# Will this change to a Trainium2 kernel pass its check?

The kernel runs 3 model parts in a row (falcon3, mt5d, qwen306) on the 8 cores of one Trainium2 chip. It is written with Tile and Bass and kept as a source tree under src/, which a build step joins into one file. The check builds it, runs it in the instruction-level simulator with the race detector on, and compares the outputs with a reference. The source before the change passes.

## The change

~~~diff
--- a/src/common/exchange.py
+++ b/src/common/exchange.py
@@ -1,5 +1,15 @@
+from concourse import mybir
+from concourse.libnrt import ArmIdentity, get_dma_mask_from_physical
+ARMS = 128
+def core_of(arm, rank):
+    first = int(arm) - int(arm) % 8
+    chip = [ArmIdentity(first + q, n=ARMS) for q in range(8)]
+    return next(a.pa for a in chip if a.logical % 8 == rank)
+def route(arm, source, target):
+    return get_dma_mask_from_physical(core_of(arm, source).phys, core_of(arm, target).phys)
 class Exchange:
     def __init__(self, k, sems, shared):
+        self.tc = k.tc
         self.block = k.tc.collective(replica_groups=[list(range(8))], sems=sems, shared_outs=shared)
         self.cc = self.block.__enter__()
         self.free = list(self.cc.sems)
@@ -11,6 +21,14 @@
         self.send(dst, src, block, repeat=pattern)
     def scatter(self, dst, src, pattern, block=False):
         self.send(dst, src, block, rearrange=pattern)
+    def to_first(self, dst, slot, src):
+        sem = self.free.pop(0)
+        for arm in self.tc.SwitchCoreId([mybir.EngineType.Pool], n=ARMS):
+            rank, target = arm.logical % 8, core_of(arm, 0)
+            self.cc.remote_dma(slot(rank), src, remote_sem=sem, pid=target.pnc, routing_id=target.rid,
+                               dma_engine_mask=route(arm, rank, 0))
+            if rank == 0:
+                self.cc.wait_inc(sem, sum(route(arm, r, 0).bit_count() for r in range(8)), acquire=[dst])
     def close(self):
         self.block.__exit__(None, None, None)
 
--- a/src/falcon3/reduce.py
+++ b/src/falcon3/reduce.py
@@ -27,7 +27,7 @@
     k.section.uses("P", p.y0T, c.ident)
     k.section.uses("VA", p.y0r, k.bank[banks[0]], k.bank[banks[1]])
 def send(k):
-    k.x.gather(k.y0_all[:, :], k.f.y0r[:], "R p f -> S (R p) f")
+    k.x.to_first(k.y0_all[:, :], lambda r: k.y0_all[32 * r:32 * r + 32, :], k.f.y0r[:])
 def store(k):
     got = k.y0_all[:, :].rearrange("(r j) d -> r j d", r=8)
     k.sp.dma_start(out=k.outs[0][0:192, :].rearrange("(r j) d -> r j d", r=8), in_=got[:, 0:24, :])
--- a/src/mt5d/reduce.py
+++ b/src/mt5d/reduce.py
@@ -17,7 +17,7 @@
     k.section.uses("V", p.x, k.bank[banks[0]])
     k.section.uses("A", k.bank[banks[1]])
 def send(k):
-    k.x.gather(k.y1_all[:, :], k.m.y1r[:], "R p f -> S (R p) f")
+    k.x.to_first(k.y1_all[:, :], lambda r: k.y1_all[24 * r:24 * r + 24, :], k.m.y1r[:])
 def store(k):
     k.sp.dma_start(out=k.outs[1][:, :], in_=k.y1_all[:, :])
 
~~~

## Review

The change replaces two gathers by to_first, which sends remote DMAs to rank 0 and waits there. The question here is how exchange.py sends in the unchanged source, which semaphores it pops and how it waits.

~~~text
$ cat -n src/common/exchange.py | sed -n '1,15p'
1	class Exchange:
2	    def __init__(self, k, sems, shared):
3	        self.block = k.tc.collective(replica_groups=[list(range(8))], sems=sems, shared_outs=shared)
4	        self.cc = self.block.__enter__()
5	        self.free = list(self.cc.sems)
6	    def send(self, dst, src, block, **pattern):
7	        sem = self.free.pop(0)
8	        inc = self.cc.remote_dma_broadcast_einops(dst, src, remote_sem=sem, **pattern)
9	        self.cc.wait_inc(sem, inc, acquire=[dst], block_collective=block)
10	    def gather(self, dst, src, pattern, block=False):
11	        self.send(dst, src, block, repeat=pattern)
12	    def scatter(self, dst, src, pattern, block=False):
13	        self.send(dst, src, block, rearrange=pattern)
14	    def close(self):
15	        self.block.__exit__(None, None, None)
~~~

exchange.py lines 6 to 9 showed one popped semaphore and a wait with acquire of dst on each core. The question here is whether falcon3/reduce.py stores y0_all on rank 0 or on each core.

~~~text
$ cat -n src/falcon3/reduce.py | sed -n '1,34p'
1	from src.common.arena import BF16
2	def add_up(k, lo, hi, bank, line):
3	    p, c = k.f, k.c
4	    n = 32 * (hi - lo)
5	    b = k.bank[bank]
6	    for s in range(8):
7	        k.pe.matmul(b[:, 0:n], c.ident[:], p.part_in[:, s, 32 * lo:32 * hi], start=s == 0, stop=False)
8	    x1 = p.x1_own[:].rearrange("p r f -> p (r f)")
9	    mm = k.pe.matmul(b[:, 0:n], c.ident[:], x1[:, 32 * lo:32 * hi], start=False, stop=True)
10	    line.wait(k.P.up(mm))
11	    copy = k.act.copy if line is k.A else k.dve.tensor_copy
12	    k.section.uses("P", p.part_in, p.x1_own, c.ident)
13	    k.section.uses("VA", p.y0T, b)
14	    return line.up(copy(p.y0T[:, lo:hi, :], b[:, 0:n].rearrange("p (i n) -> p i n", n=32)))
15	def rows(k, banks, after):
16	    p, c = k.f, k.c
17	    k.P.wait(*after)
18	    for h in range(2):
19	        b = k.bank[banks[h]].bitcast(BF16)
20	        for j in range(8):
21	            full = k.pe.transpose(b[0:32, 128 * j:128 * j + 128], p.y0T[:, 8 * h + j, :], c.ident[:])
22	        src = b[0:32, 0:1024].rearrange("p (c m n) -> p c m n", c=4, m=2)
23	        dst = p.y0r[:, 1024 * h:1024 * h + 1024].rearrange("p (c n m) -> p c m n", c=4, m=2)
24	        line, copy = (k.A, k.act.copy) if h else (k.V, k.dve.tensor_copy)
25	        line.wait(k.P.up(full))
26	        line.up(copy(dst, src))
27	    k.section.uses("P", p.y0T, c.ident)
28	    k.section.uses("VA", p.y0r, k.bank[banks[0]], k.bank[banks[1]])
29	def send(k):
30	    k.x.gather(k.y0_all[:, :], k.f.y0r[:], "R p f -> S (R p) f")
31	def store(k):
32	    got = k.y0_all[:, :].rearrange("(r j) d -> r j d", r=8)
33	    k.sp.dma_start(out=k.outs[0][0:192, :].rearrange("(r j) d -> r j d", r=8), in_=got[:, 0:24, :])
34	    k.sp.dma_start(out=k.outs[0][192:256, :].rearrange("(r j) d -> r j d", r=8), in_=got[:, 24:32, :])
~~~

The question here is where in the whole of src/ y0_all, y1_all, y0r and y1r are placed, written and read, and where k.outs and rank appear.

~~~text
$ grep -rnE 'y0_all|y1_all|y0r|y1r|k\.outs|\.rank|outs\b|shared' src
src/main.py:5:def tile_stack_falcon3_mt5d_qwen306_kernel(tc, ins, outs):
src/main.py:6:    schedule.run(tc, ins, outs)
src/schedule.py:17:        k.rank = k.pe.partition_id()
src/schedule.py:164:def run(tc, ins, outs):
src/schedule.py:165:    k = Kernel(tc, ins, outs)
src/schedule.py:173:    k.x = Exchange(k, 22, [t[:] for t in into] + [t[:, :] for t in (k.y0_all, k.y1_all, k.tail_all)])
src/qwen306/ffn.py:43:    k.sp.dma_start(out=k.outs[2][:, :], in_=k.q.y2r[:])
src/common/exchange.py:2:    def __init__(self, k, sems, shared):
src/common/exchange.py:3:        self.block = k.tc.collective(replica_groups=[list(range(8))], sems=sems, shared_outs=shared)
src/common/kernel.py:11:    def __init__(self, tc, ins, outs):
src/common/kernel.py:12:        self.tc, self.nc, self.ins, self.outs = tc, tc.nc, ins, outs
src/common/kernel.py:22:        self.y0_all = nc.dram_tensor("y0_all", [256, 2048], BF16)
src/common/kernel.py:23:        self.y1_all = nc.dram_tensor("y1_all", [192, 768], BF16)
src/mt5d/reduce.py:15:    k.section.finish(k.A.up(k.act.copy(p.y1r[:].rearrange("p (c n m) -> p c m n", c=3, m=2), src)), p.y1r)
src/mt5d/reduce.py:20:    k.x.gather(k.y1_all[:, :], k.m.y1r[:], "R p f -> S (R p) f")
src/mt5d/reduce.py:22:    k.sp.dma_start(out=k.outs[1][:, :], in_=k.y1_all[:, :])
src/mt5d/plan.py:59:        self.y1r = E.take("m_y1r", [24, 768], BF16, (M_OUT, Q_ATT))
src/falcon3/reduce.py:23:        dst = p.y0r[:, 1024 * h:1024 * h + 1024].rearrange("p (c n m) -> p c m n", c=4, m=2)
src/falcon3/reduce.py:28:    k.section.uses("VA", p.y0r, k.bank[banks[0]], k.bank[banks[1]])
src/falcon3/reduce.py:30:    k.x.gather(k.y0_all[:, :], k.f.y0r[:], "R p f -> S (R p) f")
src/falcon3/reduce.py:32:    got = k.y0_all[:, :].rearrange("(r j) d -> r j d", r=8)
src/falcon3/reduce.py:33:    k.sp.dma_start(out=k.outs[0][0:192, :].rearrange("(r j) d -> r j d", r=8), in_=got[:, 0:24, :])
src/falcon3/reduce.py:34:    k.sp.dma_start(out=k.outs[0][192:256, :].rearrange("(r j) d -> r j d", r=8), in_=got[:, 24:32, :])
src/falcon3/front.py:33:            full = k.pe.transpose(b[:, 256 * m + 128 * t:256 * m + 128 * t + 128], p.x_rows[:, t, ds(k.rank * 256 + m, 128, 2)], k.c.ident[:])
src/falcon3/plan.py:50:        self.y0r = Y.take("f_y0r", [32, 2048], BF16, (F_DOWN, M_SELF))
~~~

exchange.py showed remote_dma_broadcast_einops and wait_inc as the library calls in send. The question here is where lib/concourse defines remote_dma, wait_inc, SwitchCoreId, ArmIdentity and get_dma_mask_from_physical.

~~~text
$ grep -rnE 'def (remote_dma\w*|wait_inc|SwitchCoreId|get_dma_mask\w*|collective)\b|class (ArmIdentity|SwitchCoreId)' lib/concourse
(library or docs, not printed)
~~~

The results showed that y0_all and y1_all are DRAM tensors (kernel.py lines 22 and 23), that both stores stand under no rank test, and that y0r and y1r are taken from what their plans call Y and E. The grep pointed to wait_inc at tile.py line 727. Hazards: unwritten y0_all on other ranks, wrong counts, early reuse of the sources, blocked Pool. The question here is how wait_inc orders the acquire.

~~~text
$ cat -n lib/concourse/tile.py | sed -n '700,779p'
(library or docs, not printed)
~~~

The grep pointed to remote_dma at tile.py line 1108 beside remote_dma_broadcast_einops at line 952. The question here is which arguments remote_dma takes, on which engine it goes, and how dst and src are tracked.

~~~text
$ cat -n lib/concourse/tile.py | sed -n '1085,1164p'
(library or docs, not printed)
~~~

The grep pointed to SwitchCoreId at tile.py line 2623. The question here is how the switch runs an arm on each core, whether the arms are recorded as sibling branches, and what it asks of the engines and of the scheduler.

~~~text
$ cat -n lib/concourse/tile.py | sed -n '2600,2679p'
(library or docs, not printed)
~~~

The grep over src showed y0r in Y at falcon3/plan.py line 50 and y1r in E at mt5d/plan.py line 59. The question here is which other tiles are taken from regions Y and E, and through which stages each one lives.

~~~text
$ grep -rnE '\b[YE]\.take|\b[YE] = |\b[YE], |def take|def hold_sent|def hold_for|M_OUT|Q_ATT|M_SELF|F_DOWN|triggers|last_trigger' src
src/qwen306/plan.py:2:from src.common.stages import F_FFN2, M_CO, M_CROSS, M_FFN, M_MID, M_QKV, M_SELF, Q_ATT, Q_FFN, Q_OUT, Q_QKV
src/qwen306/plan.py:7:        self.v_past = B.take("q_v_past", [128, 16, 4, 128], BF16, (F_FFN2 + 1, Q_ATT))
src/qwen306/plan.py:10:        self.kT = C.take("q_kT", [128, 16, 512], BF16, (M_SELF, Q_ATT))
src/qwen306/plan.py:11:        self.gate = C.take("q_gate", [128, 8, 384], BF16, (M_SELF, Q_FFN))
src/qwen306/plan.py:12:        self.up = C.take("q_up", [128, 8, 384], BF16, (M_SELF, Q_FFN))
src/qwen306/plan.py:16:        late = (M_SELF, Q_OUT)
src/qwen306/plan.py:22:        E = a.region("E", 0, 8)
src/qwen306/plan.py:24:        self.qpad = E.take("q_qpad", [128, 16, 32], BF16, live)
src/qwen306/plan.py:25:        self.qrow = E.take("q_qrow", [128, 4, 32], BF16, live)
src/qwen306/plan.py:26:        self.x = E.take("q_x", [128, 8, 16], F32, live)
src/qwen306/plan.py:27:        self.x0 = E.take("q_x0", [128, 8, 16], BF16, live)
src/qwen306/plan.py:28:        self.h = E.take("q_h", [128, 8, 16], BF16, live)
src/qwen306/plan.py:29:        self.hg = E.take("q_hg", [128, 8, 16], F32, live)
src/qwen306/plan.py:30:        self.sq = E.take("q_sq", [128, 8, 16], BF16, live)
src/qwen306/plan.py:31:        self.r = E.take("q_r", [128, 16], F32, live)
src/qwen306/plan.py:32:        self.u, self.usq, self.ur, self.t = (E.take("q_" + n, [128, 48], F32, live) for n in ("u", "usq", "ur", "t"))
src/qwen306/plan.py:33:        self.q = E.take("q_q", [128, 16, 2], BF16, live)
src/qwen306/plan.py:34:        self.k = E.take("q_k", [128, 16], BF16, live)
src/qwen306/plan.py:35:        self.v = E.take("q_v", [16, 128], BF16, live)
src/qwen306/plan.py:36:        self.s2 = E.take("q_s2", [128, 16], F32, live)
src/qwen306/plan.py:37:        self.small = E.take("q_small", [128, 8], F32, live)
src/qwen306/plan.py:38:        self.p = E.take("q_p", [128, 528], BF16, live)
src/qwen306/plan.py:39:        self.pT = E.take("q_pT", [128, 5, 32], BF16, live)
src/qwen306/plan.py:40:        self.mix = E.take("q_mix", [128, 2, 16], BF16, live)
src/qwen306/plan.py:41:        self.part = [E.take(f"q_part{i}", [128, 128], BF16, live) for i in range(2)]
src/qwen306/plan.py:42:        self.g = E.take("q_g", [128, 48], F32, live)
src/qwen306/plan.py:43:        self.hid = E.take("q_hid", [128, 3, 16], BF16, live)
src/qwen306/qkv.py:5:def take_x(k, bank):
src/common/stages.py:1:F_FRONT, F_ATT, F_WO, F_WO2, F_FFN, F_FFN2, F_DOWN, F_DOWN2 = range(8)
src/common/stages.py:2:M_QKV, M_SELF, M_MID, M_CROSS, M_CO, M_FFN, M_OUT = range(8, 15)
src/common/stages.py:3:Q_QKV, Q_ATT, Q_WO, Q_FFN, Q_OUT = range(15, 20)
src/common/arena.py:35:    def take(self, name, shape, dtype, live):
src/common/stream.py:17:    def hold_sent(self, tensor):
src/common/stream.py:21:    def hold_for(self, *tensors):
src/mt5d/plan.py:2:from src.common.stages import F_ATT, F_DOWN, F_DOWN2, F_FFN, F_FFN2, F_FRONT, M_CO, M_CROSS, M_FFN, M_MID, M_OUT, M_QKV, M_SELF, Q_ATT, Q_QKV
src/mt5d/plan.py:12:        self.ck = X.take("m_ck", [128, 3, 160], BF16, (F_ATT, F_DOWN))
src/mt5d/plan.py:13:        self.cv = X.take("m_cv", [128, 384], BF16, (F_ATT, F_DOWN))
src/mt5d/plan.py:14:        self.cv2 = X.take("m_cv2", [32, 384], BF16, (F_ATT, F_DOWN))
src/mt5d/plan.py:27:        self.k_all = B.take("m_k_all", [128, 8, 144], BF16, (M_QKV, M_SELF))
src/mt5d/plan.py:28:        self.v_all = [B.take(f"m_v_all{u}", [96, 768], BF16, (M_QKV, M_SELF)) for u in range(2)]
(66 lines in all)
~~~

The plan grep was cut at 40 lines and printed no line of falcon3/plan.py. The question here is where falcon3/plan.py puts Y and which tiles share its bytes.

~~~text
$ cat -n src/falcon3/plan.py | sed -n '8,50p'
8	        self.x_rows = A.take("f_x_rows", [128, 2, 2048], BF16, EARLY)
9	        self.xT = A.take("f_xT", [128, 16, 256], BF16, EARLY)
10	        self.wq, self.wk, self.wv = (A.take(f"f_w{n}", [128, 16, 256], BF16, EARLY) for n in "qkv")
11	        self.wo = A.take("f_wo", [128, 16, 256], BF16, (F_FRONT, F_WO2))
12	        self.gate, self.up = (a.region(f"B{i}").take(f"f_{n}", [128, 16, 1024], BF16, (F_FRONT, F_FFN)) for i, n in enumerate(("gate", "up")))
13	        self.down = a.region("C").take("f_down", [128, 8, 2048], BF16, (F_FRONT, M_QKV))
14	        E = a.region("E")
15	        self.mix_all = [E.take(f"f_mix_all{t}", [128, 8, 256], BF16, (F_ATT, F_WO2)) for t in range(2)]
16	        self.x1_all = [E.take(f"f_x1_all{t}", [128, 8, 256], BF16, (F_WO, F_FFN2)) for t in range(2)]
17	        self.x1_own = E.take("f_x1_own", [128, 8, 64], BF16, (F_WO2, M_SELF))
18	        self.ssq_all = E.take("f_ssq_all", [8, 256], F32, (F_WO, F_FFN))
19	        self.part_in = a.region("E", 0).take("f_part_in", [128, 8, 512], BF16, (F_DOWN, M_SELF))
20	        self.part = a.region("E", 8).take("f_part", [128, 8, 512], BF16, (F_DOWN, M_QKV))
21	        self.junk = a.region("E", 8).take("f_junk", [128, 2048], BF16, EARLY)
22	        S = a.region("S", 0, 8)
23	        self.q, self.k, self.v = (S.take(f"f_{n}", [128, 2, 256], BF16, (F_FRONT, F_ATT)) for n in "qkv")
24	        self.mix = [S.take(f"f_mix{t}", [128, 256], BF16, (F_ATT, F_WO2)) for t in range(2)]
25	        self.x_ownT = S.take("f_x_ownT", [128, 2, 256], BF16, (F_FRONT, F_WO2))
26	        self.rbc = S.take("f_rbc", [128, 256], F32, (F_FRONT, F_FFN2))
27	        self.small = S.take("f_small", [128, 16], F32, (F_FRONT, F_FFN))
28	        F = a.region("S", 8, 9)
29	        self.t1, self.t2 = (F.take(f"f_t{i}", [128, 2, 256], F32, EARLY) for i in (1, 2))
30	        self.cos, self.sin = (F.take(f"f_{n}", [128, 256], F32, EARLY) for n in ("cos", "sin"))
31	        self.cos_rows, self.sin_rows = (F.take(f"f_{n}_rows", [128, 2, 128], BF16, EARLY) for n in ("cos", "sin"))
32	        self.diag = F.take("f_diag", [128, 2, 128], F32, EARLY)
33	        self.gain, self.gain_raw = F.take("f_gain", [128, 16], F32, EARLY), F.take("f_gain_raw", [128, 16], BF16, EARLY)
34	        W = a.region("S", 8, 8)
35	        self.x1f = [W.take(f"f_x1f{t}", [128, 2, 128], F32, (F_WO, F_FFN)) for t in range(2)]
36	        self.x1g = [W.take(f"f_x1g{t}", [128, 256], BF16, (F_WO, F_FFN)) for t in range(2)]
37	        self.sq = [W.take(f"f_sq{t}", [128, 256], BF16, (F_WO, F_WO2)) for t in range(2)]
38	        self.x1b = W.take("f_x1b", [128, 8, 64], BF16, (F_WO, F_FFN))
39	        self.ssq = W.take("f_ssq", [1, 256], F32, (F_WO, F_FFN))
40	        self.diag2 = W.take("f_diag2", [128, 2, 128], F32, (F_WO, F_FFN))
41	        T = a.region("S", 17, 4)
42	        self.s = [T.take(f"f_s{t}", [128, 256], F32, (F_ATT, F_ATT)) for t in range(2)]
43	        self.p = [T.take(f"f_p{t}", [128, 256], BF16, (F_ATT, F_ATT)) for t in range(2)]
44	        self.pT = [T.take(f"f_pT{t}", [128, 2, 128], BF16, (F_ATT, F_ATT)) for t in range(2)]
45	        self.hid = a.region("S", 0).take("f_hid", [128, 8, 256], BF16, (F_FFN, M_QKV))
46	        self.act = [a.region("S", 4 + 3 * t).take(f"f_act{t}", [128, 256], F32, (F_FFN, F_FFN2)) for t in range(2)]
47	        self.glu = [a.region("S", 16 + 2 * t).take(f"f_glu{t}", [128, 2, 256], F32, (F_FFN, F_FFN2)) for t in range(2)]
48	        Y = a.region("S", 8, 5)
49	        self.y0T = Y.take("f_y0T", [128, 16, 32], BF16, (F_DOWN, M_SELF))
50	        self.y0r = Y.take("f_y0r", [32, 2048], BF16, (F_DOWN, M_SELF))
~~~

falcon3/plan.py lines 48 to 50 put y0r in region S from 8 KiB, after y0T, with a nominal end at M_SELF. The plan grep showed qwen306 tiles in region E from its start, for 8 KiB, and a late span from M_SELF. The question here is whether a qwen306 tile lies on the bytes of y0r.

~~~text
$ cat -n src/qwen306/plan.py | sed -n '4,46p'
4	    def __init__(self, a):
5	        self.w_in = {}
6	        B = a.region("B1")
7	        self.v_past = B.take("q_v_past", [128, 16, 4, 128], BF16, (F_FFN2 + 1, Q_ATT))
8	        self.k_rows = B.take("q_k_rows", [128, 16, 4, 128], BF16, (F_FFN2 + 1, Q_QKV))
9	        C = a.region("C")
10	        self.kT = C.take("q_kT", [128, 16, 512], BF16, (M_SELF, Q_ATT))
11	        self.gate = C.take("q_gate", [128, 8, 384], BF16, (M_SELF, Q_FFN))
12	        self.up = C.take("q_up", [128, 8, 384], BF16, (M_SELF, Q_FFN))
13	        self.sum1 = C.take("q_sum1", [128, 8, 128], BF16, (M_CO, Q_OUT))
14	        self.sum2 = C.take("q_sum2", [128, 8, 128], BF16, (M_CO, Q_OUT))
15	        A = a.region("A")
16	        late = (M_SELF, Q_OUT)
17	        self.wq = A.take("q_wq", [128, 8, 256], BF16, late)
18	        self.wk = A.take("q_wk", [128, 8, 128], BF16, late)
19	        self.wv = A.take("q_wv", [128, 8, 128], BF16, late)
20	        self.wo = A.take("q_wo", [128, 2, 1024], BF16, late)
21	        self.down = A.take("q_down", [128, 3, 1024], BF16, late)
22	        E = a.region("E", 0, 8)
23	        live = (M_CO, Q_OUT)
24	        self.qpad = E.take("q_qpad", [128, 16, 32], BF16, live)
25	        self.qrow = E.take("q_qrow", [128, 4, 32], BF16, live)
26	        self.x = E.take("q_x", [128, 8, 16], F32, live)
27	        self.x0 = E.take("q_x0", [128, 8, 16], BF16, live)
28	        self.h = E.take("q_h", [128, 8, 16], BF16, live)
29	        self.hg = E.take("q_hg", [128, 8, 16], F32, live)
30	        self.sq = E.take("q_sq", [128, 8, 16], BF16, live)
31	        self.r = E.take("q_r", [128, 16], F32, live)
32	        self.u, self.usq, self.ur, self.t = (E.take("q_" + n, [128, 48], F32, live) for n in ("u", "usq", "ur", "t"))
33	        self.q = E.take("q_q", [128, 16, 2], BF16, live)
34	        self.k = E.take("q_k", [128, 16], BF16, live)
35	        self.v = E.take("q_v", [16, 128], BF16, live)
36	        self.s2 = E.take("q_s2", [128, 16], F32, live)
37	        self.small = E.take("q_small", [128, 8], F32, live)
38	        self.p = E.take("q_p", [128, 528], BF16, live)
39	        self.pT = E.take("q_pT", [128, 5, 32], BF16, live)
40	        self.mix = E.take("q_mix", [128, 2, 16], BF16, live)
41	        self.part = [E.take(f"q_part{i}", [128, 128], BF16, live) for i in range(2)]
42	        self.g = E.take("q_g", [128, 48], F32, live)
43	        self.hid = E.take("q_hid", [128, 3, 16], BF16, live)
44	        S = a.region("S", 8, 5)
45	        self.y2T = S.take("q_y2T", [128, 8, 16], F32, (Q_FFN, Q_OUT))
46	        self.y2r = S.take("q_y2r", [16, 1024], BF16, (Q_FFN, Q_OUT))
~~~

The plans showed q_y2r at S plus 8.5 KiB over y0r at S plus 9 KiB. The question here is how the simulator treats DRAM that nothing wrote, and NaN read by a DMA.

~~~text
$ grep -rnE '[Uu]ninitiali[sz]ed.*(DRAM|HBM|read|memory|SBUF|NaN)|(DRAM|HBM|dram).*(uninit|NaN|nan\b|poison|never.writ|unwritten)|(NaN|poison).*(DRAM|HBM|dram|memory)|check_uninitialized_reads' lib/concourse
(library or docs, not printed)
~~~

The grep pointed to bass_interp_rust.pyi line 1165, on a check for reads of unwritten DRAM, and to owned_host_bytes_rust.pyi line 28, on a poison file of 0xFF bytes. The question here is what the check does with a DRAM read and with NaN.

~~~text
$ cat -n lib/concourse/bass_interp_rust.pyi | sed -n '1120,1180p'
(library or docs, not printed)
~~~

The stub mentions a check for uninitialized DRAM reads and has the options check_uninitialized_reads, on by default, require_nnan and require_finite; it did not show which message comes first. The stores of y0_all and y1_all stand under no rank test, while the change fills both on rank 0. The question here is whether the run on 8 cores stops at those stores.

## Verdict

1. The change replaces the gathers of y0r and y1r, which filled y0_all and y1_all on each core, by sends to rank 0; exchange.py lines 6 to 9 had a wait on each core.
2. Semaphores: each call still pops one slot. tile.py lines 754 to 760 and 2646 to 2648 say arms may announce different totals and the join pads the rest, so a missing wait on ranks 1 to 7 likely blocks nothing. The total is the sum of the mask bits; this count stays open but likely agrees.
3. Source reuse: y2r lies over y0r (qwen306/plan.py lines 44 to 46, falcon3/plan.py lines 48 to 50). tile.py lines 1119 to 1123 give a send that names no local_sem, as here, a completion semaphore that releases in_ap. That the join carries it to the section that writes y2r is likely, not shown.
4. Pool order: the arms hold sends and a marker that executes nothing, so a block there is unlikely.
5. The heaviest risk: kernel.py lines 22 and 23 make both tensors plain DRAM, and falcon3/reduce.py lines 31 to 34 and mt5d/reduce.py line 22 store them with no rank test. On ranks 1 to 7 nothing writes them after the change, so the stores copy unwritten DRAM. The stubs show 0xFF poison, NaN in BF16, and checks for unwritten reads and NaN. Likely the run stops on NaN; whether it is named an unwritten read stays open.

Forecast: NaN or inf.

## The check

~~~text
tile_stack_falcon3_mt5d_qwen306.py: 41 modules, 1682 lines
E   concourse.bass_interp.WorkerFailure: Worker process crashed during simulation: 2 (exit code 1), 3 (exit code 1), 4 (exit code 1), 5 (exit code 1), 6 (exit code 1), 7 (exit code 1), 8 (exit code 1)
E   Worker 2 raised bass_rust.NonfiniteError: y0_all has 393216 nan elements, 100%
E   caused by RuntimeError: in instruction I-3101: OpDebugInfo(OpDebugInfoData { op_name: None, tensorizer_id: None, filename: Some("tile_stack_falcon3_mt5d_qwen306.py"), lineno: Some(756), bass_funcname: Some("falcon3_reduce__store"), kernel_name: Some("test_tile_stack_falcon3_mt5d_qwen306:timed_kernel"), 
E   (The other workers' errors are in this exception's `raised`, and on stderr.)
1 failed
~~~

## Finding the cause

The run showed worker 2 stopping at the store with 393216 NaN elements of y0_all and workers 2 to 8 crashing, while worker 1 is not in the list. Whether a cure that stores on rank 0 alone passes rests on which cores' outputs are compared. The question here is what check.log prints of the test's own lines and of its comparison.

~~~text
$ grep -rnE 'assert|compare|outputs?\b|test_|rank|shard|worker|core' check.log
2:INFO: coresim phase load the stock activation tables: 2.48s wall, 1.21s cpu in this process
3:INFO: coresim shared blob: 0.04GiB/core x 8 cores = 0.36GiB (poisoned at alloc) less 0.11GiB of inputs used in place; top mems: falcon3_w_up=0.00GiB, falcon3_w_gate=0.00GiB, falcon3_w_down=0.00GiB, qwen306_v_past=0.00GiB, qwen306_k_past=0.00GiB, mt5d_w_v=0.00GiB, mt5d_w_q=0.00GiB, mt5d_w_o=0.00GiB; the run needs 0.3G
4:INFO: coresim phase allocate and poison shared mems (85 mems): 0.77s wall, 3.38s cpu in this process
5:INFO: forking 8 workers as a tree
6:Worker: 1, cores: [0]
7:Worker: 2, cores: [1]
8:Worker: 3, cores: [2]
9:Worker: 4, cores: [3]
10:Worker: 5, cores: [4]
11:Worker: 6, cores: [5]
12:Worker: 7, cores: [6]
13:Worker: 8, cores: [7]
14:INFO: coresim phase fork 8 workers: 0.67s wall, 0.55s cpu in this process
15:INFO: coresim phase copy 0.2 GB of inputs into 8 cores (0.1 GB used in place): 0.13s wall, 0.13s cpu in this process
17:RuntimeError: in instruction I-3101: OpDebugInfo(OpDebugInfoData { op_name: None, tensorizer_id: None, filename: Some("tile_stack_falcon3_mt5d_qwen306.py"), lineno: Some(756), bass_funcname: Some("falcon3_reduce__store"), kernel_name: Some("test_tile_stack_falcon3_mt5d_qwen306:time
35:RuntimeError: in instruction I-3101: OpDebugInfo(OpDebugInfoData { op_name: None, tensorizer_id: None, filename: Some("tile_stack_falcon3_mt5d_qwen306.py"), lineno: Some(756), bass_funcname: Some("falcon3_reduce__store"), kernel_name: Some("test_tile_stack_falcon3_mt5d_qwen306:time
53:RuntimeError: in instruction I-3101: OpDebugInfo(OpDebugInfoData { op_name: None, tensorizer_id: None, filename: Some("tile_stack_falcon3_mt5d_qwen306.py"), lineno: Some(756), bass_funcname: Some("falcon3_reduce__store"), kernel_name: Some("test_tile_stack_falcon3_mt5d_qwen306:time
71:RuntimeError: in instruction I-3101: OpDebugInfo(OpDebugInfoData { op_name: None, tensorizer_id: None, filename: Some("tile_stack_falcon3_mt5d_qwen306.py"), lineno: Some(756), bass_funcname: Some("falcon3_reduce__store"), kernel_name: Some("test_tile_stack_falcon3_mt5d_qwen306:time
89:RuntimeError: in instruction I-3101: OpDebugInfo(OpDebugInfoData { op_name: None, tensorizer_id: None, filename: Some("tile_stack_falcon3_mt5d_qwen306.py"), lineno: Some(756), bass_funcname: Some("falcon3_reduce__store"), kernel_name: Some("test_tile_stack_falcon3_mt5d_qwen306:time
107:RuntimeError: in instruction I-3101: OpDebugInfo(OpDebugInfoData { op_name: None, tensorizer_id: None, filename: Some("tile_stack_falcon3_mt5d_qwen306.py"), lineno: Some(756), bass_funcname: Some("falcon3_reduce__store"), kernel_name: Some("test_tile_stack_falcon3_mt5d_qwen306:tim
[cut]
~~~

The message names the store in falcon3/reduce.py, which each core runs. The question here is where other kernels in the library use SwitchCoreId.

~~~text
$ grep -rnE 'SwitchCoreId\(|tc\.If\(|switch_core_id\(' lib/concourse/kernels
(library or docs, not printed)
~~~

src/build.py joins the sources. The question here is whether build.py has rules on module form or names that a patch must respect.

~~~text
$ cat -n src/build.py | sed -n '1,60p'
1	"""Joins the modules under src/ into the graded kernel file: python src/build.py [output file].
2	
3	The modules import each other as usual, by full path: "from src.common.arena import place", "from src.common import arena".
4	The walk starts at src/main.py. In the joined file each module's top-level names get the module's path as a prefix, so two
5	modules may use the same name. Not supported: "import *", imports of src modules inside a function, look-ups of a
6	module's names by string (globals(), getattr on a module), assignments to another module's names.
7	"""
8	import ast
9	import json
10	import sys
11	from pathlib import Path
12	
13	SRC = Path(__file__).resolve().parent
14	NAME = (SRC / "NAME").read_text().strip()
15	FUNCS = (ast.FunctionDef, ast.AsyncFunctionDef, ast.Lambda)
16	COMPS = (ast.ListComp, ast.SetComp, ast.DictComp, ast.GeneratorExp)
17	
18	
19	def path_of(module):
20	    return SRC.parent / (module.replace(".", "/") + ".py")
21	
22	
23	def bound(nodes):
24	    """Names that these statements bind in their own scope."""
25	    out, todo = set(), list(nodes)
26	    while todo:
27	        n = todo.pop()
28	        if isinstance(n, (ast.FunctionDef, ast.AsyncFunctionDef, ast.ClassDef)):
29	            out.add(n.name)
30	        elif isinstance(n, (ast.Import, ast.ImportFrom)):
31	            out |= {(a.asname or a.name).split(".")[0] for a in n.names}
32	        elif isinstance(n, COMPS):
33	            todo += [x for x in ast.walk(n) if isinstance(x, ast.NamedExpr)]
34	        elif not isinstance(n, ast.Lambda):
35	            if isinstance(n, ast.Name) and not isinstance(n.ctx, ast.Load):
36	                out.add(n.id)
37	            if isinstance(n, (ast.ExceptHandler, ast.MatchAs, ast.MatchStar)) and n.name:
38	                out.add(n.name)
39	            todo += ast.iter_child_nodes(n)
40	    return out
41	
42	
43	class Module:
44	    def __init__(self, name):
45	        self.name, self.text = name, path_of(name).read_text()
46	        self.tree = ast.parse(self.text, str(path_of(name)))
47	        self.prefix = "" if name == "src.main" else name.removeprefix("src.").replace(".", "_") + "__"
48	        self.names, self.modules, self.drop, self.edits, self.strong, self.futures = {}, {}, [], [], set(), []
49	        for n in ast.walk(self.tree):
50	            ours = isinstance(n, ast.ImportFrom) and (n.level or (n.module or "").split(".")[0] == "src")
51	            ours = ours or isinstance(n, ast.Import) and any(a.name.split(".")[0] == "src" for a in n.names)
52	            if ours and (n not in self.tree.body or getattr(n, "level", 0)):
53	                sys.exit(f"{path_of(name)}:{n.lineno}: import src modules at the top of the file, by full path")
54	            if ours:
55	                self.drop.append(n)
56	                for a in n.names:
57	                    if isinstance(n, ast.Import):
58	                        if not a.asname:
59	                            sys.exit(f"{path_of(name)}:{n.lineno}: write 'import {a.name} as x'")
60	                        self.modules[a.asname] = a.name
~~~

bass2jax.py line 2211 passes sim_require_finite on as require_finite. The question here is which lines of bass2jax.py collect each core's outputs or treat an output that nothing wrote.

~~~text
$ grep -rnE 'uninitiali|never.writ|unwritten|replicat|out_specs|every output|each core'"'"'s out|outputs? of (core|every|each)' lib/concourse/bass2jax.py
(library or docs, not printed)
~~~

No line showed a comparison. The question here is which test lines check.log prints in its lines 130 to 185.

~~~text
$ cat -n check.log | sed -n '130,185p'
141	bass_rust.NonfiniteError: y0_all has 393216 nan elements, 100%
155	E   concourse.bass_interp.WorkerFailure: Worker process crashed during simulation: 2 (exit code 1), 3 (exit code 1), 4 (exit code 1), 5 (exit code 1), 6 (exit code 1), 7 (exit code 1), 8 (exit code 1)
156	E   Worker 2 raised bass_rust.NonfiniteError: y0_all has 393216 nan elements, 100%
157	E   caused by RuntimeError: in instruction I-3101: OpDebugInfo(OpDebugInfoData { op_name: None, tensorizer_id: None, filename: Some("tile_stack_falcon3_mt5d_qwen306.py"), lineno: Some(756), bass_funcname: Some("falcon3_reduce__store"), kernel_name: Some("test_tile_stack_falcon3_mt5d_qwen306:timed_kernel"), ant_traceback: Some("  File \"test_sim_stack_falcon3_mt5d_qwen306.py\", line 1161, in test_tile_stack_falcon3_mt5d_qwen306\n    _rtest()\n  File \"test_sim_stack_falcon3_mt5d_qwen306.py\", line 867, in test_tile_stack_falcon3_mt5d_qwen306\n    _ret = tile_stack_falcon3_mt5d_qwen306_kernel(tc, ins, outs)\n  File \"src/main.py:6, in tile_stack_falcon3_mt5d_qwen306_kernel\n    schedule__run(tc, ins, outs)\n  File \"src/schedule.py:177, in schedule__run\n    schedule__qwen306(k)\n  
158	E   (The other workers' errors are in this exception's `raised`, and on stderr.)
160	INFO     concourse:_compat.py:1108   [tile-sched] seeded slot tags at schedule_block entry: 0
161	INFO     concourse:_compat.py:1108 coresim phase load the stock activation tables: 2.48s wall, 1.21s cpu in this process
162	INFO     concourse:_compat.py:1108 coresim shared blob: 0.04GiB/core x 8 cores = 0.36GiB (poisoned at alloc) less 0.11GiB of inputs used in place; top mems: falcon3_w_up=0.00GiB, falcon3_w_gate=0.00GiB, falcon3_w_down=0.00GiB, qwen306_v_past=0.00GiB, qwen306_k_past=0.00GiB, mt5d_w_v=0.00GiB, mt5d_w_q=0.00GiB, mt5d_w_o=0.00GiB; the run needs 0.3GiB (extra 0.0GiB), 0.3GiB fits
163	INFO     concourse:_compat.py:1108 coresim phase allocate and poison shared mems (85 mems): 0.77s wall, 3.38s cpu in this process
164	INFO     concourse.worker_tree:worker_tree.py:479 forking 8 workers as a tree
165	INFO     concourse:_compat.py:1108 coresim phase fork 8 workers: 0.67s wall, 0.55s cpu in this process
166	INFO     concourse:_compat.py:1108 coresim phase copy 0.2 GB of inputs into 8 cores (0.1 GB used in place): 0.13s wall, 0.13s cpu in this process
~~~

In bass_interp.py, line 4341 zips outputs with cores. The question here is whether the simulator's host side hands back each core's outputs and what it does for one that nothing wrote.

~~~text
$ cat -n lib/concourse/bass_interp.py | sed -n '4310,4360p'
(library or docs, not printed)
~~~

The grep pointed to subchip_allgather.py line 181, a SwitchCoreId in a Tile kernel over several lines. The question here is which engines it passes and how plain DMA starts stand inside such an arm.

~~~text
$ cat -n lib/concourse/kernels/custom_comms/subchip_allgather.py | sed -n '165,225p'
(library or docs, not printed)
~~~

subchip_allgather.py lines 181 to 202 showed Pool arms with a wait after them; check.log line 141 names NaN in y0_all and no output comparison. The stores are issued on k.sp, so an arm around them likely needs the SP engine. The question here is the name of that engine's type in Tile code.

~~~text
$ grep -rnE 'EngineType\.SP\b' lib/concourse/tile.py
(nothing)
~~~

tile.py showed no line with EngineType.SP, so the name is still open. The question here is whether mybir.pyi declares the members of the EngineType class, and which one stands for the sync engine.

~~~text
$ grep -rnE 'class EngineType|^    (SP|Pool|Activation|PE|DVE)\b' lib/concourse/mybir.pyi
(nothing)
~~~

mybir.pyi gave no line for the pattern, so the name of the sync engine's type is still open. The question here is which lines of lib/concourse spell that type or take it from nc.sync.

~~~text
$ grep -rnE 'EngineType\.SP\b|nc\.sync\.engine\b' lib/concourse
(library or docs, not printed)
~~~

The last result showed that mybir.EngineType.SP exists and that bass.py line 1447 builds an engine on it. What stays open is whether the outputs of ranks 1 to 7 are compared. The question here is whether the kernel passes with the two stores in rank 0's arms on SP.

The message names y0_all on worker 2: 393216 NaN elements, 100 percent, in the first DMA of store in falcon3/reduce.py; 192 rows by 2048 columns give 393216. kernel.py lines 22 and 23 make y0_all and y1_all DRAM tensors of each core, and check.log line 3 says that the shared blob is poisoned at allocation. The change replaced the gathers in both reduce.py files by to_first, whose destination is the core of rank 0, but left both stores without a rank test. So workers 2 to 8, ranks 1 to 7, read y0_all that no core filled; worker 1 is not in the list. The store of y1_all has the same fault, later in the order of schedule.py. The stores belong on rank 0, where the rows arrive.

~~~diff
--- a/src/common/exchange.py
+++ b/src/common/exchange.py
@@ -29,6 +29,10 @@
                                dma_engine_mask=route(arm, rank, 0))
             if rank == 0:
                 self.cc.wait_inc(sem, sum(route(arm, r, 0).bit_count() for r in range(8)), acquire=[dst])
+    def at_first(self):
+        for arm in self.tc.SwitchCoreId([mybir.EngineType.SP], n=ARMS):
+            if arm.logical % 8 == 0:
+                yield arm
     def close(self):
         self.block.__exit__(None, None, None)
 
--- a/src/falcon3/reduce.py
+++ b/src/falcon3/reduce.py
@@ -30,6 +30,7 @@
     k.x.to_first(k.y0_all[:, :], lambda r: k.y0_all[32 * r:32 * r + 32, :], k.f.y0r[:])
 def store(k):
     got = k.y0_all[:, :].rearrange("(r j) d -> r j d", r=8)
-    k.sp.dma_start(out=k.outs[0][0:192, :].rearrange("(r j) d -> r j d", r=8), in_=got[:, 0:24, :])
-    k.sp.dma_start(out=k.outs[0][192:256, :].rearrange("(r j) d -> r j d", r=8), in_=got[:, 24:32, :])
+    for _ in k.x.at_first():
+        k.sp.dma_start(out=k.outs[0][0:192, :].rearrange("(r j) d -> r j d", r=8), in_=got[:, 0:24, :])
+        k.sp.dma_start(out=k.outs[0][192:256, :].rearrange("(r j) d -> r j d", r=8), in_=got[:, 24:32, :])
 
--- a/src/mt5d/reduce.py
+++ b/src/mt5d/reduce.py
@@ -19,5 +19,6 @@
 def send(k):
     k.x.to_first(k.y1_all[:, :], lambda r: k.y1_all[24 * r:24 * r + 24, :], k.m.y1r[:])
 def store(k):
-    k.sp.dma_start(out=k.outs[1][:, :], in_=k.y1_all[:, :])
+    for _ in k.x.at_first():
+        k.sp.dma_start(out=k.outs[1][:, :], in_=k.y1_all[:, :])
 
~~~

The NaN message on y0_all should go, since ranks 1 to 7 no longer read y0_all or y1_all. The kernel likely passes if the outputs of rank 0 alone are compared. If each core's outputs are compared, the run likely ends with NaN in the outputs of ranks 1 to 7.

~~~text
tile_stack_falcon3_mt5d_qwen306.py: 41 modules, 1688 lines
Relative error of output 0 in the simulator: 4.502e-03
Relative error of output 1 in the simulator: 7.182e-03
Relative error of output 2 in the simulator: 7.093e-03
1 passed
~~~

The fix was run again with one part left out at a time (lines of the changed kernel):
- src/common/exchange.py:32: needed; without it: E   AttributeError: 'common_exchange__Exchange' object has no attribute 'at_first'. Did you mean: 'to_first'?
- src/falcon3/reduce.py:33: needed; without it: E   concourse.bass_interp.WorkerFailure: Worker process crashed during simulation: 2 (exit code 1), 3 (exit code 1), 4 (exit code 1), 5 (exit code 1), 6 (exit code 1), 7 (exit code 1), 8 (exit code 1)
- src/mt5d/reduce.py:22: needed; without it: E   concourse.bass_interp.WorkerFailure: Worker process crashed during simulation: 2 (exit code 1), 3 (exit code 1), 4 (exit code 1), 5 (exit code 1), 6 (exit code 1), 7 (exit code 1), 8 (exit code 1)

## Why

The change replaced the gathers in falcon3/reduce.py and mt5d/reduce.py by to_first, which sends the rows of y0r and y1r to the core of rank 0. Both store functions still ran on each core. On ranks 1 to 7 nothing then filled y0_all, and worker 2 stopped in falcon3's store with 393216 NaN elements, 100 percent; workers 2 to 8 crashed. With both stores placed in rank 0's arms, the kernel passed. Leaving out either guard crashed workers 2 to 8 again; those lines name no tensor, so NaN in y1_all without mt5d's guard is likely, not shown.

In these runs, the stores of y0_all and y1_all held where each core that ran them had been sent the rows, and failed where cores without the rows ran one of them too.

Read before the verdict: src/common/exchange.py:1-15, src/falcon3/reduce.py:1-34, lib/concourse/tile.py:700-779, lib/concourse/tile.py:1085-1164, lib/concourse/tile.py:2600-2679, src/falcon3/plan.py:8-50, src/qwen306/plan.py:4-46, lib/concourse/bass_interp_rust.pyi:1120-1180.
